# Will this change to a Trainium2 kernel pass its check?

The kernel runs 3 model parts in a row (unet, rnnt, qwen05) on the 8 cores of one Trainium2 chip. It is written with Tile and Bass and kept as a source tree under src/, which a build step joins into one file. The check builds it, runs it in the instruction-level simulator with the race detector on, and compares the outputs with a reference. The source before the change passes.

## The change

~~~diff
--- a/src/common/order.py
+++ b/src/common/order.py
@@ -19,14 +19,16 @@
         self.early = []
     def finished(self, line, n, *tensors):
         self.early.append((line, n, tensors))
-def look(k, name):
+def look(k, name, tensors):
     nc, t = k.nc, k.c.looks[name]
-    if name == "act":
-        nc.scalar.copy(t[0:1, 0:1], t[0:1, 4:5])
-    else:
-        (nc.vector if name == "dve" else nc.gpsimd).memset(t[0:1, 0:1], 0.0)
+    for out in [t, *tensors]:
+        at = out[0:1, out.shape[1] - 1 : out.shape[1]] if out is not t else t[0:1, 0:1]
+        if name == "act":
+            nc.scalar.copy(at, t[0:1, 4:5])
+        else:
+            (nc.vector if name == "dve" else nc.gpsimd).memset(at, 0.0)
 @contextmanager
-def section(k, **uses):
+def section(k, early={}, **uses):
     done, lines = {}, k.lines
     lines.early = []
     for name in uses:
@@ -34,7 +36,7 @@
     with k.tc.tile_critical(done=done):
         for name in sorted(set(uses) - {"pe"}) if "pe" in uses else ():
             uses[name] = [*uses[name], k.c.looks[name]]
-            look(k, name)
+            look(k, name, early.get(name, ()))
         yield lines
         for line, n, tensors in [(getattr(lines, e), getattr(lines, e).n, t) for e, t in uses.items()] + lines.early:
             done.setdefault((line.sem, n), []).extend(t[:] for t in tensors)
--- a/src/qwen05/norm.py
+++ b/src/qwen05/norm.py
@@ -44,7 +44,7 @@
     nc, v, n, twice = k.nc, k.nc.vector, work.w, slice(0, cf.C - cf.FIRST)
     psum = k.arena.over(2)
     pe = [rows, work.scaled, k.c.ident, *psum, *k.arena.over(cf.X)]
-    with order.section(k, act=[rows, work.sq, n], pe=pe, dve=[rows, work.sq, work.scaled, n, p.cols, *psum], pool=[n, k.c.neg_half]) as s:
+    with order.section(k, dict(pool=[n]), act=[rows, work.sq, n], pe=pe, dve=[rows, work.sq, work.scaled, n, p.cols, *psum], pool=[n, k.c.neg_half]) as s:
         s.act.up(nc.scalar.activation(out=work.sq[:, twice.stop :], in_=rows[:, twice.stop :], func=ACTF.Square, scale=cf.C**-0.5, accum_out=n[:, 0:1]))
         s.dve.up(v.scalar_tensor_tensor(out=work.sq[:, twice], in0=rows[:, twice], scalar=2.0 / cf.C, in1=rows[:, twice], op0=ALU.mult, op1=ALU.mult, accum_out=n[:, 1:2]))
         s.dve.wait(s.act, s.act.n)
--- a/src/rnnt/plan.py
+++ b/src/rnnt/plan.py
@@ -19,7 +19,7 @@
         group = lambda name, n=1: [put(f"r_{name}{g}", [128, n * len(tiles), 16], F32) for g, tiles in enumerate(GROUPS)]
         self.sig, self.cand, self.out, self.fc, self.ig = group("sig", 3), group("cand"), group("out"), group("fc"), group("ig")
         self.trail = put("r_trail", [128, 5, 64], BF16)
-        self.stats, self.mv, self.w = put("r_stats", [64, 2, 6], F32), put("r_mv", [64, 2], F32), put("r_w", [64, 4], F32)
+        self.stats, self.mv, self.w = put("r_stats", [64, 2, 6], F32), put("r_mv", [64, 2], F32), put("r_w", [64, 8], F32)
         self.hn, self.h = put("r_hn", [64, 640], BF16), put("r_h", [128, 5, 64], BF16)
         self.sq, self.scaled = put("r_sq", [64, 640], BF16), put("r_scaled", [64, 640], BF16)
         self.hid = put("r_hid", [128, 10, 64], BF16)
--- a/src/unet/norms.py
+++ b/src/unet/norms.py
@@ -14,15 +14,15 @@
     return [pair[0:80, b, 0 : cf.HALF] for b in range(2)]
 def send(k, p, n, beside=lambda: None):
     x = n % 2
-    k.x.gather([(cf.KT * x + t, out[:], p.h[x][t :: cf.KT, :]) for t, out in enumerate(p.every[x])], "R p t -> S (R p) t")
+    k.x.gather([(cf.KT * x + t, out[:], p.h[x][t :: cf.KT, 0 : cf.T]) for t, out in enumerate(p.every[x])], "R p t -> S (R p) t")
     beside()
     if cf.FILL[n]:
         fill.run(k, k.arena.pairs[2], p.zeros, cf.FILL[n])
-def open_section(k, p, source, turned=()):
+def open_section(k, p, source, h, turned=()):
     small = [*p.norm, *k.arena.over(*BANKS), k.c.groups, k.c.centers]
-    return order.section(k, pe=[*small, *turned], dve=[*small, *source], pool=[p.w, k.c.neg_half], act=[p.w, *source])
-def convolved(k, p, w, h, pair, n, x=None):
-    return open_section(k, p, [pair], [*conv.uses(w, h, pair)["pe"], p.pend[n], *([k.c.ident, x] if x else [])])
+    return order.section(k, dict(act=[h], pool=[p.w]), pe=[*small, *turned], dve=[*small, *source], pool=[p.w, k.c.neg_half], act=[p.w, *source])
+def convolved(k, p, w, h, pair, n, out, x=None):
+    return open_section(k, p, [pair], out, [*conv.uses(w, h, pair)["pe"], p.pend[n], *([k.c.ident, x] if x else [])])
 def normed(k, s, p, w, h, pair, n, out, gain, bias, func, x=None):
     groupnorm.center(k, k.arena.banks(BANKS[0]), p.pend[n][:], start=True, stop=False)
     for b, done in enumerate(conv.emit(k, s, w, h, pair, x)):
@@ -32,7 +32,7 @@
 def first(k, p):
     pair = k.arena.pairs[0]
     ps = turn.view(pair[:, 0, :], 80, cf.T)
-    with open_section(k, p, [pair, *p.pend], [*p.rows, k.c.ident]) as s:
+    with open_section(k, p, [pair, *p.pend], p.h[0], [*p.rows, k.c.ident]) as s:
         groupnorm.stats(k, s, halves(ps), p)
         s.dve.wait(s.dve, columns.to_columns(k, s, p.cols[:], [rows[:] for rows in p.rows], BANKS[0]))
         s.dve.up(k.nc.vector.tensor_add(p.pend[0][:], p.col["b_c1c"], p.col["time"]))
@@ -43,11 +43,11 @@
     with order.section(k, dve=[pair, p.x]) as s:
         s.dve.up(k.nc.vector.tensor_copy(p.x[:], ps))
 def second(k, p, pair):
-    with convolved(k, p, p.w1, p.every[0], pair, 0) as s:
+    with convolved(k, p, p.w1, p.every[0], pair, 0, p.h[1]) as s:
         normed(k, s, p, p.w1, p.every[0], pair, 0, p.h[1], "g_r2", "b_r2", ACTF.Silu)
     send(k, p, 1)
 def third(k, p, pair, beside):
-    with convolved(k, p, p.w2, p.every[1], pair, 1, p.x) as s:
+    with convolved(k, p, p.w2, p.every[1], pair, 1, p.h[0], p.x) as s:
         normed(k, s, p, p.w2, p.every[1], pair, 1, p.h[0], "g_at", "b_at", ACTF.Identity, p.x)
     send(k, p, 2, beside)
     with order.section(k, act=[pair, p.res, p.pend[2]]) as s:
--- a/src/unet/plan.py
+++ b/src/unet/plan.py
@@ -10,7 +10,7 @@
         self.yout = k.arena.region("unet out")("u_yout", [96, 640], BF16)
         put = k.arena.region("unet convs")
         self.w1, self.w2 = put("u_w1", [128, 3, 5, 80], BF16), put("u_w2", [128, 3, 5, 80], BF16)
-        second = put("u_h1", [80, 768], BF16)
+        second = put("u_h1", [80, 784], BF16)
         put = k.arena.region("unet work")
         self.xs = put("u_xs", [128, 6, 80], BF16)
         self.rows = [put(f"u_rows{i}", [n, 80], BF16) for i, n in enumerate(cf.SPLIT)]
@@ -19,7 +19,7 @@
         self.bq8, self.pend = put("u_bq8", [128, 2], F32), [put(f"u_pend{i}", [80, 1], F32) for i in range(3)]
         self.stats, self.w = put("u_stats", [80, 2, 6], F32), put("u_w", [80, 16], F32)
         self.x = put("u_x", [80, 768], BF16)
-        self.h = [put("u_h0", [80, 768], BF16), second]
+        self.h = [put("u_h0", [80, 784], BF16), second]
         gathers = (put, k.arena.region("unet gathers"))
         self.every = [[place(f"u_every{n}{t}", [128, 768], BF16) for t in range(5)] for n, place in enumerate(gathers)]
         self.res = put("u_res", [80, 8, 96], F32)
~~~

## Review

The diff changes look and section in src/common/order.py, so that an engine writes row 0 of a named tile's last column before the section yields. This look reads lines 1 to 60 of that file: what does section declare to Tile as done, what does look write, and what are the lines that up and wait count on?

~~~text
$ cat -n src/common/order.py | sed -n '1,60p'
1	from contextlib import contextmanager
2	class Line:
3	    def __init__(self, tc, engine, name):
4	        self.engine, self.sem, self.n = engine, tc.alloc_semaphore(name), 0
5	    def up(self, inst):
6	        inst.then_inc(self.sem, 1)
7	        self.n += 1
8	        return self.n
9	    def wait(self, other, n):
10	        if n > 0:
11	            self.engine.wait_ge(other.sem, n)
12	    def own(self):
13	        self.wait(self, self.n)
14	class Lines:
15	    def __init__(self, tc):
16	        nc = tc.nc
17	        self.pe, self.act, self.dve = Line(tc, nc.tensor, "pe"), Line(tc, nc.scalar, "act"), Line(tc, nc.vector, "dve")
18	        self.pool = Line(tc, nc.gpsimd, "pool")
19	        self.early = []
20	    def finished(self, line, n, *tensors):
21	        self.early.append((line, n, tensors))
22	def look(k, name):
23	    nc, t = k.nc, k.c.looks[name]
24	    if name == "act":
25	        nc.scalar.copy(t[0:1, 0:1], t[0:1, 4:5])
26	    else:
27	        (nc.vector if name == "dve" else nc.gpsimd).memset(t[0:1, 0:1], 0.0)
28	@contextmanager
29	def section(k, **uses):
30	    done, lines = {}, k.lines
31	    lines.early = []
32	    for name in uses:
33	        getattr(lines, name).n = 0
34	    with k.tc.tile_critical(done=done):
35	        for name in sorted(set(uses) - {"pe"}) if "pe" in uses else ():
36	            uses[name] = [*uses[name], k.c.looks[name]]
37	            look(k, name)
38	        yield lines
39	        for line, n, tensors in [(getattr(lines, e), getattr(lines, e).n, t) for e, t in uses.items()] + lines.early:
40	            done.setdefault((line.sem, n), []).extend(t[:] for t in tensors)
41	def joined(k, *stages):
42	    uses = {}
43	    for stage in stages:
44	        for line, tensors in stage.uses().items():
45	            uses[line] = uses.get(line, []) + tensors
46	    with section(k, **uses) as s:
47	        for stage in stages:
48	            stage.emit(s)
49	    for stage in stages:
50	        stage.send()
51	class Stage:
52	    def __init__(self, k):
53	        self.k = k
54	    def uses(self):
55	        return {}
56	    def send(self):
57	        pass
58	class Table(Stage):
59	    def __init__(self, k, func):
60	        self.k, self.func = k, func
~~~

Lines 34 to 40 of src/common/order.py show that section gives tile_critical a done table of tiles per semaphore count, and lines 22 to 27 show that look issues its instruction without up. The diff adds writes to p.h and p.w through open_section. This look reads src/unet/norms.py: who writes and reads p.h and p.w, and is p.h among the tiles declared?

~~~text
$ cat -n src/unet/norms.py | sed -n '1,60p'
1	from concourse import mybir
2	from src.common import columns
3	from src.common import fill
4	from src.common import groupnorm
5	from src.common import order
6	from src.common import turn
7	from src.unet import config as cf
8	from src.unet import conv
9	ACTF = mybir.ActivationFunctionType
10	BANKS = (2, 3)
11	def halves(t):
12	    return [t[:, 0 : cf.HALF], t[:, cf.HALF : cf.T]]
13	def banks(pair):
14	    return [pair[0:80, b, 0 : cf.HALF] for b in range(2)]
15	def send(k, p, n, beside=lambda: None):
16	    x = n % 2
17	    k.x.gather([(cf.KT * x + t, out[:], p.h[x][t :: cf.KT, :]) for t, out in enumerate(p.every[x])], "R p t -> S (R p) t")
18	    beside()
19	    if cf.FILL[n]:
20	        fill.run(k, k.arena.pairs[2], p.zeros, cf.FILL[n])
21	def open_section(k, p, source, turned=()):
22	    small = [*p.norm, *k.arena.over(*BANKS), k.c.groups, k.c.centers]
23	    return order.section(k, pe=[*small, *turned], dve=[*small, *source], pool=[p.w, k.c.neg_half], act=[p.w, *source])
24	def convolved(k, p, w, h, pair, n, x=None):
25	    return open_section(k, p, [pair], [*conv.uses(w, h, pair)["pe"], p.pend[n], *([k.c.ident, x] if x else [])])
26	def normed(k, s, p, w, h, pair, n, out, gain, bias, func, x=None):
27	    groupnorm.center(k, k.arena.banks(BANKS[0]), p.pend[n][:], start=True, stop=False)
28	    for b, done in enumerate(conv.emit(k, s, w, h, pair, x)):
29	        s.dve.wait(s.pe, done)
30	        groupnorm.stats(k, s, [banks(pair)[b]], p, b)
31	    groupnorm.run(k, s, banks(pair), out, halves(out), p, p.col[gain], p.col[bias], func, BANKS, pending=True)
32	def first(k, p):
33	    pair = k.arena.pairs[0]
34	    ps = turn.view(pair[:, 0, :], 80, cf.T)
35	    with open_section(k, p, [pair, *p.pend], [*p.rows, k.c.ident]) as s:
36	        groupnorm.stats(k, s, halves(ps), p)
37	        s.dve.wait(s.dve, columns.to_columns(k, s, p.cols[:], [rows[:] for rows in p.rows], BANKS[0]))
38	        s.dve.up(k.nc.vector.tensor_add(p.pend[0][:], p.col["b_c1c"], p.col["time"]))
39	        s.dve.up(k.nc.vector.tensor_copy(p.pend[1][:], p.col["b_c2c"]))
40	        s.dve.up(k.nc.vector.tensor_add(p.pend[2][:], p.col["b_c2c"], p.col["b_o"]))
41	        groupnorm.run(k, s, halves(ps), p.h[0], halves(p.h[0]), p, p.col["g_r1"], p.col["b_r1"], ACTF.Silu, BANKS)
42	    send(k, p, 0)
43	    with order.section(k, dve=[pair, p.x]) as s:
44	        s.dve.up(k.nc.vector.tensor_copy(p.x[:], ps))
45	def second(k, p, pair):
46	    with convolved(k, p, p.w1, p.every[0], pair, 0) as s:
47	        normed(k, s, p, p.w1, p.every[0], pair, 0, p.h[1], "g_r2", "b_r2", ACTF.Silu)
48	    send(k, p, 1)
49	def third(k, p, pair, beside):
50	    with convolved(k, p, p.w2, p.every[1], pair, 1, p.x) as s:
51	        normed(k, s, p, p.w2, p.every[1], pair, 1, p.h[0], "g_at", "b_at", ACTF.Identity, p.x)
52	    send(k, p, 2, beside)
53	    with order.section(k, act=[pair, p.res, p.pend[2]]) as s:
54	        for b, part in enumerate(banks(pair)):
55	            out = p.res[:].rearrange("c r (n s) -> c n r s", s=16)[:, 3 * b : 3 * b + 3, :, :]
56	            s.act.up(k.nc.scalar.activation(out=out, in_=part.rearrange("c (n r s) -> c n r s", n=3, s=16), func=ACTF.Identity, bias=p.pend[2][:], scale=1.0))
57	    k.x.scatter([(cf.RESID, p.resid_d[:, :], p.res[:])], "R c S t -> S (R c) t")
~~~

Lines 29 to 41 of src/unet/norms.py pass p.h whole as well as by halves to groupnorm.run, and no list in lines 21 to 25 names p.h. Line 23 gives p.w to pool and act, and p.norm to pe and dve. This look opens src/common/groupnorm.py: which columns of w are used, by which engines and after which waits, and what is done with the whole output?

~~~text
$ cat -n src/common/groupnorm.py | sed -n '1,70p'
1	from concourse import mybir
2	from src.common import roots
3	ALU = mybir.AluOpType
4	EPS = 1e-6
5	def stats(k, s, parts, t, first=0):
6	    for i, part in enumerate(parts):
7	        s.dve.up(k.nc.vector.bn_stats(out=t.stats[:, first + i, :], in_=part))
8	def center(k, ps, x, start, stop):
9	    return k.nc.tensor.matmul(ps[0:80, 0:1], lhsT=k.c.centers[:], rhs=x, start=start, stop=stop)
10	def run(k, s, parts, h, outs, t, gain, bias, func, banks, pending=False):
11	    nc, v, w, dve, (ps, ps2) = k.nc, k.nc.vector, t.w, s.dve, (k.arena.banks(n) for n in banks)
12	    def then(inst):
13	        dve.wait(dve, dve.up(inst))
14	    mean, var, shifted, scale, shift, square, spread, root, steep = (w[:, i : i + 1] for i in range(9))
15	    dev, spreads = ps[0:80, 0:1], ps2[0:80, 0:1]
16	    dve.own()
17	    s.pe.wait(dve, dve.up(v.bn_aggr(out=w[:, 0:2], in_=t.stats[:, 0 : len(parts), :])))
18	    dve.wait(s.pe, s.pe.up(center(k, ps, mean, start=not pending, stop=True)))
19	    nc.tensor.matmul(spreads, lhsT=k.c.groups[:], rhs=var, start=True, stop=False)
20	    s.pe.wait(dve, dve.up(v.tensor_scalar(out=square, in0=dev, scalar1=dev, scalar2=None, op0=ALU.mult)))
21	    done = s.pe.up(nc.tensor.matmul(spreads, lhsT=k.c.groups[:], rhs=square, start=False, stop=True))
22	    then(v.tensor_sub(shifted, mean, dev))
23	    dve.wait(s.pe, done)
24	    s.pool.wait(dve, dve.up(v.tensor_scalar(out=spread, in0=spreads, scalar1=EPS, scalar2=None, op0=ALU.add)))
25	    then(v.tensor_mul(steep, shifted, gain))
26	    dve.wait(s.pool, roots.inverse(k, s, root, spread))
27	    dve.up(v.scalar_tensor_tensor(out=shift, in0=steep, scalar=root, in1=bias, op0=ALU.mult, op1=ALU.subtract, reverse1=True))
28	    s.act.wait(dve, dve.up(v.tensor_mul(scale, root, gain)))
29	    if func == mybir.ActivationFunctionType.Identity:
30	        dve.own()
31	        last = dve.up(v.tensor_scalar(out=outs.pop(), in0=parts[-1], scalar1=scale, scalar2=shift, op0=ALU.mult, op1=ALU.add))
32	        s.finished(dve, last, h)
33	    for part, out in zip(parts, outs):
34	        n = s.act.up(nc.scalar.activation(out=out, in_=part, func=func, scale=scale, bias=shift))
35	    s.finished(s.act, n, h)
~~~

Lines 14 and 24 to 34 of src/common/groupnorm.py use w columns 0 to 8, write the halves of h on act and, for Identity, one half on dve, and name h only through finished. What waits a tile gets inside a critical section now decides. From tile_critical at line 34 of src/common/order.py: where is it explained or built in the docs?

~~~text
$ grep -rnE critical docs
(library or docs, not printed)
~~~

From line 34 of src/common/order.py: which lines of lib/concourse build a critical section and consume its done table?

~~~text
$ grep -rnE 'tile_critical|critical|done=|done\b.*dict' lib/concourse
(library or docs, not printed)
~~~

The docs search pointed to docs/trainium-docs/programming-models/02-tile.md, lines 118 to 155, for the body of a critical section, and the library search pointed to tile_critical in lib/concourse/tile_rust.pyi at line 849. From the docs page: which engines wait for which tiles with done given?

~~~text
$ cat -n docs/trainium-docs/programming-models/02-tile.md | sed -n '114,182p'
(library or docs, not printed)
~~~

The page, lines 118 and 153 to 172, leaves the order of a body's instructions among themselves to the kernel, has Tile, with done given, add the waits that a body instruction needs on what came before on its tensors, and takes tensors that alloc_sbuf_tensor_at put on shared bytes under different names as aliases; whether p.h is hand-placed is open. Still to be weighed are column collisions in w, n or h, moved bytes, and waits lost or cyclic. From the diff hunk in src/unet/plan.py: where do u_h0, u_h1 and u_w lie?

~~~text
$ cat -n src/unet/plan.py | sed -n '1,60p'
1	from src.common.arena import BF16, F32
2	from src.unet import config as cf
3	class Plan:
4	    def __init__(self, k):
5	        put = k.arena.region("unet weights")
6	        self.wqk, self.wk2, self.wq2 = (put(f"u_w{n}", [128, 5, 128], BF16) for n in ("qk", "k2", "q2"))
7	        self.wv, self.bv = put("u_wv", [128, 5, 192], BF16), put("u_bv", [128, 192], BF16)
8	        self.wo = put("u_wo", [128, 5, 640], BF16)
9	        self.y, self.yrows = put("u_y", [128, 5, 96], BF16), put("u_yrows", [96, 640], BF16)
10	        self.yout = k.arena.region("unet out")("u_yout", [96, 640], BF16)
11	        put = k.arena.region("unet convs")
12	        self.w1, self.w2 = put("u_w1", [128, 3, 5, 80], BF16), put("u_w2", [128, 3, 5, 80], BF16)
13	        second = put("u_h1", [80, 768], BF16)
14	        put = k.arena.region("unet work")
15	        self.xs = put("u_xs", [128, 6, 80], BF16)
16	        self.rows = [put(f"u_rows{i}", [n, 80], BF16) for i, n in enumerate(cf.SPLIT)]
17	        self.qrows = put("u_qrows", [3, 128], BF16)
18	        self.cols, self.qcols = put("u_cols", [80, 10], F32), put("u_qcols", [128, 3], F32)
19	        self.bq8, self.pend = put("u_bq8", [128, 2], F32), [put(f"u_pend{i}", [80, 1], F32) for i in range(3)]
20	        self.stats, self.w = put("u_stats", [80, 2, 6], F32), put("u_w", [80, 16], F32)
21	        self.x = put("u_x", [80, 768], BF16)
22	        self.h = [put("u_h0", [80, 768], BF16), second]
23	        gathers = (put, k.arena.region("unet gathers"))
24	        self.every = [[place(f"u_every{n}{t}", [128, 768], BF16) for t in range(5)] for n, place in enumerate(gathers)]
25	        self.res = put("u_res", [80, 8, 96], F32)
26	        self.mine = put("u_mine", [128, 5, 96], BF16)
27	        self.q, self.k = put("u_q", [64, 768], BF16), put("u_k", [64, 768], BF16)
28	        self.q2, self.k2, self.v = put("u_q2", [128, 96], BF16), put("u_k2", [128, 768], BF16), put("u_v", [128, 6, 192], BF16)
29	        self.p = [place(f"u_p{i}", [128, 768], BF16) for i, place in enumerate((put, put, k.arena.region("unet more")))]
30	        self.pt = [put(f"u_pt{i}", [128, 768], BF16) for i in range(2)]
31	        self.soft = put("u_soft", [128, 8, 4], F32)
32	        self.mix, self.last = [put(f"u_mix{t}", [128, 64], BF16) for t in range(6)], put("u_last", [96, 128], BF16)
33	        self.mixes, self.mixt = put("u_mixes", [96, 8, 64], BF16), put("u_mixt", [128, 5, 96], BF16)
34	        self.resid = put("u_resid", [128, 5, 96], F32)
35	        self.zeros = k.arena.region("zeros")("u_zeros", [128, 512], F32)
36	        k.nc.vector.memset(self.zeros[:], 0.0)
37	        self.slots = k.arena.region("unet slots")("u_slots", [96, 8, 640], BF16)
38	        self.resid_d = k.nc.dram_tensor("u_resid_d", [640, 96], F32)
39	        self.col = {n: self.cols[:, i : i + 1] for i, n in enumerate(cf.GAINS)}
40	        self.norm = [self.stats, self.w, self.cols]
41	        self.shared = [*self.every[0], *self.every[1], self.resid_d, self.mixes, self.slots]
~~~

Lines 11 to 34 of src/unet/plan.py put u_h1 last in region "unet convs" and u_h0 ahead of u_every0 to the end of "unet work", so 16 more BF16 columns lengthen both. From k.arena.region there: where do these regions start and end, which regions share their bytes, and what width is cf.T?

~~~text
$ grep -rnE 'def region|unet (convs|work|gathers|more|out|slots|weights)|alloc_sbuf_tensor_at|rnnt|\bT\b.*= |HALF\b.*= ' src
src/main.py:5:def tile_stack_unet_rnnt_qwen05_kernel(tc, ins, outs):
src/qwen05/config.py:1:T = 512
src/qwen05/config.py:4:HALF = 256
src/qwen05/plan.py:53:        out = k.arena.region("rnnt out")
src/qwen05/up.py:28:                made.append(s.pe.up(matmul.accumulate(k, ps[0:n, b, 0 : cf.HALF], terms, gate=m == b == 0)))
src/NAME:1:stack_unet_rnnt_qwen05
src/schedule.py:9:from src.rnnt import layer as rnnt_layer
src/schedule.py:10:from src.rnnt import load as rnnt_load
src/schedule.py:11:from src.rnnt import plan as rnnt_plan
src/schedule.py:17:    u, r, q = unet_plan.Plan(k), rnnt_plan.Plan(k), qwen_plan.Plan(k)
src/schedule.py:22:            send(unet_load.second(k, u) + [by_sp] + rnnt_load.w_in(k, r, 1, 2))
src/schedule.py:23:            beside(values + rnnt_load.first(k, r))
src/schedule.py:26:            rnnt_layer.prepare(k, r)
src/schedule.py:28:            send(rnnt_load.w_in(k, r, 2, 5))
src/schedule.py:31:            send(unet_load.fourth(k, u) + rnnt_load.second(k, r)[:1])
src/schedule.py:33:            send(rnnt_load.second(k, r)[1:] + rnnt_load.third(k, r))
src/schedule.py:35:        calls = rnnt_layer.ahead(k, r)
src/schedule.py:56:        send(unet_load.first(k, u) + rnnt_load.w_in(k, r, 0, 1))
src/schedule.py:65:        gates = rnnt_layer.steps(k, r, u.y, u.yrows, u.yout)
src/schedule.py:67:        send(qwen_load.gate(k, w[0], 0, 0, 3) + rnnt_load.fourth(k, r) + qwen_load.projections(k, w[0], 0) + qwen_load.gate(k, w[0], 0, 3), gates)
src/schedule.py:70:        rnnt_layer.mlp(k, r, u.yrows)
src/common/arena.py:10:    "unet out": (11.25, 12.5),
src/common/arena.py:11:    "unet weights": (12.5, 27.5),
src/common/arena.py:12:    "rnnt rows": (12.5, 15.25),
src/common/arena.py:14:    "rnnt weights": (27.5, 109),
src/common/arena.py:15:    "unet gathers": (54, 62),
src/common/arena.py:16:    "unet convs": (62, 68.5),
src/common/arena.py:21:    "unet work": (109, 145.5),
src/common/arena.py:22:    "rnnt work": (109, 141.5),
src/common/arena.py:23:    "rnnt vectors": (145.5, 151.5),
src/common/arena.py:24:    "rnnt state": (165.5, 166.25),
src/common/arena.py:25:    "rnnt out": (22.5, 27.5),
src/common/arena.py:26:    "unet slots": (151.75, 161.75),
src/common/arena.py:29:    "unet more": (164, 165.5),
src/common/arena.py:45:    def region(self, name):
src/common/arena.py:56:        return self.arena.nc.alloc_sbuf_tensor_at(name, list(shape), dtype, offset=self.arena.base + at)
src/rnnt/down.py:1:from src.rnnt import config as cf
src/rnnt/down.py:2:from src.rnnt import project
src/rnnt/first.py:4:from src.rnnt import config as cf
src/rnnt/first.py:5:from src.rnnt import lstm
(76 lines in all)
~~~

Lines 15, 16 and 21 of src/common/arena.py put "unet gathers" at 54 to 62, "unet convs" at 62 to 68.5 and "unet work" at 109 to 145.5, inside or upon the spans of "rnnt weights" (27.5 to 109) and "rnnt work"; cf.T for unet was not shown. This look reads on in src/common/arena.py: how are offsets rounded, what checks a region's end, and how are aliases made?

~~~text
$ cat -n src/common/arena.py | sed -n '1,75p'
1	from concourse import mybir
2	F32, BF16 = mybir.dt.float32, mybir.dt.bfloat16
3	BYTES = {F32: 4, BF16: 2}
4	BANK = 512
5	KB = 1024
6	SIZE = 207 * KB + 512
7	REGIONS = {
8	    "consts": (0, 1.75),
9	    "tables": (1.75, 11.25),
10	    "unet out": (11.25, 12.5),
11	    "unet weights": (12.5, 27.5),
12	    "rnnt rows": (12.5, 15.25),
13	    "qwen first": (15.25, 22.5),
14	    "rnnt weights": (27.5, 109),
15	    "unet gathers": (54, 62),
16	    "unet convs": (62, 68.5),
17	    "qwen weights 1": (27.5, 70.5),
18	    "qwen half 0": (70.75, 97.75),
19	    "qwen shared": (97.75, 109),
20	    "qwen half 1": (109, 141.5),
21	    "unet work": (109, 145.5),
22	    "rnnt work": (109, 141.5),
23	    "rnnt vectors": (145.5, 151.5),
24	    "rnnt state": (165.5, 166.25),
25	    "rnnt out": (22.5, 27.5),
26	    "unet slots": (151.75, 161.75),
27	    "qwen weights 0": (162, 205),
28	    "zeros": (162, 164),
29	    "unet more": (164, 165.5),
30	    "angles": (205, 207.5),
31	    "qwen slots": (162, 190),
32	}
33	class Arena:
34	    def __init__(self, tc):
35	        self.nc = tc.nc
36	        self.slab = self.nc.alloc_sbuf_tensor("arena", [128, SIZE], mybir.dt.uint8)
37	        self.base = self.nc.sbuf_base - SIZE
38	        sizes = {0: 2, 2: 1, 3: 1, 4: 2, 6: 2}
39	        self.psum = {n: self.nc.alloc_psum_tensor(f"banks{n}", [128, count, BANK], F32) for n, count in sizes.items()}
40	        self.pairs = {n // 2: self.psum[n] for n in (0, 4, 6)}
41	    def banks(self, n):
42	        return self.psum[n][:, 0, :] if n in self.psum else self.psum[n - 1][:, 1, :]
43	    def over(self, *banks):
44	        return [t for n, t in self.psum.items() if not banks or {n, n + t.shape[1] - 1} & set(banks)]
45	    def region(self, name):
46	        return Region(self, *(int(kb * KB) for kb in REGIONS[name]))
47	class Region:
48	    def __init__(self, arena, at, end):
49	        self.arena, self.at, self.end = arena, at, end
50	    def __call__(self, name, shape, dtype):
51	        size = BYTES[dtype]
52	        for n in shape[1:]:
53	            size *= n
54	        at, self.at = self.at, self.at + -(-size // 32) * 32
55	        assert at % 32 == 0 and self.at <= self.end, (name, self.at / KB, self.end / KB)
56	        return self.arena.nc.alloc_sbuf_tensor_at(name, list(shape), dtype, offset=self.arena.base + at)
~~~

Lines 45 to 56 of src/common/arena.py round each tile up to 32 bytes and assert the region's end, so r_w keeps its slot and u_h0 moves what follows it in "unet work" by 32 bytes. From the norm.py hunk: which columns of n and w are used, how wide is each tile handed in as w, who reads p.h, and what are cf.T and cf.SPLIT?

~~~text
$ grep -rnE '\bn\[:, |\bn = |n, twice|self\.w\b|\.h\[|\bp\.h\b|u\.h\b|^SPLIT|^T = |^T, |, T\b.* = |^HALF|SPLIT.* = |norm\.run\(|norm\.[a-z]+\(k|def inverse|uses\[name\]|section\(k, dict' src
src/qwen05/down.py:6:        self.k, self.h, self.w = k, h, w
src/qwen05/down.py:9:        return dict(pe=[h.hid, self.w.down, *psum], act=psum, dve=psum)
src/qwen05/down.py:11:        k, h, w = self.k, self.h, self.w
src/qwen05/down.py:18:                n = cf.HT[m][1]
src/qwen05/norm.py:14:        v, h, n = self.k.nc.vector, self.h, self.h.norm
src/qwen05/norm.py:29:            self.scaled = [(s.dve, s.dve.up(v.tensor_scalar_mul(h.h[:, 0 : cf.WIDE], h.x[0], scale[0])))]
src/qwen05/norm.py:30:            self.scaled.append((s.act, s.act.up(self.k.nc.scalar.activation(out=h.h[:, cf.WIDE :], in_=h.x[1], func=ACTF.Copy, scale=scale[1]))))
src/qwen05/norm.py:35:            s.dve.wait(s.pe, s.pe.up(turn.blocks(self.k, ps, [h.h[:, t * 128 : t * 128 + 128] for t in range(cf.KT)], cf.ROWS)))
src/qwen05/norm.py:44:    nc, v, n, twice = k.nc, k.nc.vector, work.w, slice(0, cf.C - cf.FIRST)
src/qwen05/norm.py:48:        s.act.up(nc.scalar.activation(out=work.sq[:, twice.stop :], in_=rows[:, twice.stop :], func=ACTF.Square, scale=cf.C**-0.5, accum_out=n[:, 0:1]))
src/qwen05/norm.py:49:        s.dve.up(v.scalar_tensor_tensor(out=work.sq[:, twice], in0=rows[:, twice], scalar=2.0 / cf.C, in1=rows[:, twice], op0=ALU.mult, op1=ALU.mult, accum_out=n[:, 1:2]))
src/qwen05/norm.py:52:        s.pool.wait(s.dve, s.dve.up(v.tensor_scalar(out=n[:, 2:3], in0=n[:, 0:1], scalar1=n[:, 1:2], scalar2=cf.EPS, op0=ALU.add, op1=ALU.add)))
src/qwen05/norm.py:58:        s.dve.wait(s.pool, roots.inverse(k, s, n[:, 3:4], n[:, 2:3]))
src/qwen05/norm.py:59:        s.pe.wait(s.dve, s.dve.up(v.tensor_scalar_mul(work.scaled[:], rows[:], n[:, 3:4])))
src/qwen05/config.py:1:T = 512
src/qwen05/config.py:4:HALF = 256
src/qwen05/project.py:13:        self.k, self.p, self.h, self.w = k, p, h, w
src/qwen05/project.py:15:        k, p, h, w = self.k, self.p, self.h, self.w
src/qwen05/project.py:20:        k, p, h, w = self.k, self.p, self.h, self.w
src/qwen05/mixed.py:7:        self.k, self.h, self.w = k, h, w
src/qwen05/mixed.py:10:        return dict(pe=[h.mixes, h.mixt, self.w.o, k.c.ident, *psum, h.bank], dve=[*psum, h.mixt])
src/qwen05/mixed.py:17:                w = self.w.o[:, r, b * cf.WIDE : (b + 1) * cf.WIDE]
src/qwen05/up.py:10:        self.k, self.p, self.h, self.w, self.tiles, self.norm = k, p, h, w, tiles, norm
src/qwen05/up.py:12:        k, p, h, w = self.k, self.p, self.h, self.w
src/qwen05/up.py:19:        k, p, h, w, norm = self.k, self.p, self.h, self.w, self.norm
src/qwen05/heads.py:6:        self.k, self.p, self.h, self.w, self.norm, self.behind = k, p, h, w, norm, behind
src/qwen05/heads.py:15:            out.append(attend.Item(q=q, keys=keys, shape=(1, 128 * (t + 1)), masked=True, values=values, bias=p.bv[:, self.w.layer, rows], out=h.mix[t % 2][:, rows]))
src/qwen05/heads.py:20:        parts = dict(pe=[h.q, self.w.v, *known, p.mask, k.c.ident, *p.p, *p.pt, *psum], act=[*psum, h.soft, *p.p, *p.pt], dve=[*psum, h.soft, *p.pt, p.bv])
src/qwen05/heads.py:35:        fill = (self.w.v[:].rearrange("p t c -> p (t c)"), cf.STEP_FILL)
src/schedule.py:73:        qwen_norm.first(k, q, r.yrows, r)
src/common/stream.py:12:    n = BYTES[load.tensor.dtype]
src/common/order.py:4:        self.engine, self.sem, self.n = engine, tc.alloc_semaphore(name), 0
src/common/order.py:33:        getattr(lines, name).n = 0
src/common/order.py:36:            uses[name] = [*uses[name], k.c.looks[name]]
src/common/roots.py:2:def inverse(k, s, out, x, at=0):
src/common/groupnorm.py:34:        n = s.act.up(nc.scalar.activation(out=out, in_=part, func=func, scale=scale, bias=shift))
src/common/attend.py:19:        n = step
src/common/attend.py:39:        n = step - lag
src/common/attend.py:54:        n = step - lag - 1
src/rnnt/first.py:18:                n = (hi - lo) * len(tiles)
(62 lines in all)
~~~

Lines 48 to 59 of src/qwen05/norm.py use n columns 0 to 3, and the one norm call listed, src/schedule.py line 73, hands in r, so column 7 of the widened r_w is free there; p.h readers and cf.SPLIT did not show. Who reads p.h, and what are T and SPLIT?

~~~text
$ grep -rnE '\bp\.h\b|\bu\.h\b|^(T|KT|SPLIT|HALF|GROUPS|T, .*) = |put\(f?"r_|put = .*rnnt|region\("rnnt|\bp\.w\b' src
src/qwen05/config.py:1:T = 512
src/qwen05/config.py:3:KT = 7
src/qwen05/config.py:4:HALF = 256
src/qwen05/plan.py:53:        out = k.arena.region("rnnt out")
src/common/exchange.py:2:GROUPS = [list(range(8))]
src/rnnt/config.py:2:HALF = 320
src/rnnt/config.py:3:KT = 5
src/rnnt/config.py:7:GROUPS = ((0, 1), (2, 3, 4))
src/rnnt/project.py:29:    return dict(pe=[p.w_o, p.trail, pair], act=[pair, p.w, p.hn], dve=[pair, p.stats, p.mv, p.w, p.hn], pool=[p.w, k.c.neg_half])
src/rnnt/project.py:37:    s.pool.wait(s.dve, s.dve.up(v.tensor_scalar(out=p.w[:, 0:1], in0=p.mv[:, 1:2], scalar1=cf.EPS, scalar2=None, op0=ALU.add)))
src/rnnt/project.py:38:    s.dve.wait(s.pool, roots.inverse(k, s, p.w[:, 1:2], p.w[:, 0:1]))
src/rnnt/project.py:40:        out=p.w[:, 2:3], in0=p.mv[:, 0:1], scalar1=p.w[:, 1:2], scalar2=-1.0, op0=ALU.mult, op1=ALU.mult)))
src/rnnt/project.py:41:    s.act.up(k.nc.scalar.activation(out=p.hn[:, COLS[1]], in_=outs[1], func=ACTF.Identity, scale=p.w[:, 1:2], bias=p.w[:, 2:3]))
src/rnnt/project.py:42:    s.dve.up(v.tensor_scalar(out=p.hn[:, COLS[0]], in0=outs[0], scalar1=p.mv[:, 0:1], scalar2=p.w[:, 1:2], op0=ALU.subtract, op1=ALU.mult))
src/rnnt/plan.py:6:        put = k.arena.region("rnnt weights")
src/rnnt/plan.py:7:        self.w_in, self.w_back = put("r_win", [128, 5, 2560], BF16), put("r_wback", [128, 5, 2560], BF16)
src/rnnt/plan.py:8:        self.w_o = put("r_wo", [128, 5, 640], BF16)
src/rnnt/plan.py:9:        self.w_up, self.w_down = put("r_wup", [128, 5, 1280], BF16), put("r_wdown", [128, 10, 640], BF16)
src/rnnt/plan.py:10:        put = k.arena.region("rnnt vectors")
src/rnnt/plan.py:11:        self.rows, self.cols = put("r_rows", [COUNT, 128], BF16), put("r_cols", [128, COUNT], F32)
src/rnnt/plan.py:12:        self.bias = put("r_bias", [64, 2, 640], BF16)
src/rnnt/plan.py:13:        self.hc = [put("r_h0", [16, 640], BF16), put("r_c0", [16, 640], BF16)]
src/rnnt/plan.py:14:        put = k.arena.region("rnnt rows")
src/rnnt/plan.py:15:        self.yrows = put("r_yrows", [64, 640], BF16)
src/rnnt/plan.py:16:        put = k.arena.region("rnnt work")
src/rnnt/plan.py:17:        state = k.arena.region("rnnt state")
src/rnnt/plan.py:19:        group = lambda name, n=1: [put(f"r_{name}{g}", [128, n * len(tiles), 16], F32) for g, tiles in enumerate(GROUPS)]
src/rnnt/plan.py:21:        self.trail = put("r_trail", [128, 5, 64], BF16)
src/rnnt/plan.py:22:        self.stats, self.mv, self.w = put("r_stats", [64, 2, 6], F32), put("r_mv", [64, 2], F32), put("r_w", [64, 4], F32)
src/rnnt/plan.py:23:        self.hn, self.h = put("r_hn", [64, 640], BF16), put("r_h", [128, 5, 64], BF16)
src/rnnt/plan.py:24:        self.sq, self.scaled = put("r_sq", [64, 640], BF16), put("r_scaled", [64, 640], BF16)
src/rnnt/plan.py:25:        self.hid = put("r_hid", [128, 10, 64], BF16)
src/rnnt/up.py:9:    return dict(pe=[p.hn, p.h, p.w_up, p.bias, k.c.ident, *psum], act=[p.cols, p.hid, *psum], dve=[p.cols, p.h, p.hid, *psum], pool=[])
src/rnnt/up.py:20:            out=p.h[:, t, :], in0=ps[:, t * n : t * n + n], scalar1=p.col["g_m"][:, t : t + 1], scalar2=p.col["b_m"][:, t : t + 1], op0=ALU.mult, op1=ALU.add))
src/rnnt/up.py:27:        mm = matmul.accumulate(k, ps, ((p.w_up[:, t, m * 128 : m * 128 + 128], p.h[:, t, :]) for t in range(cf.KT)))
src/unet/config.py:1:T = 768
src/unet/config.py:4:KT = 5
src/unet/config.py:5:HALF = 384
src/unet/config.py:12:SPLIT = (4, 6)
src/unet/norms.py:17:    k.x.gather([(cf.KT * x + t, out[:], p.h[x][t :: cf.KT, :]) for t, out in enumerate(p.every[x])], "R p t -> S (R p) t")
(44 lines in all)
~~~

src/unet/config.py has T 768 and SPLIT (4, 6); the gather at line 17 of src/unet/norms.py and the p.h arguments above are the uses shown of unet's p.h (p.h in src/rnnt is r_h), the list being cut at 40 of 44 lines. From the changed signatures and the pool write to w: who else calls open_section, convolved, section positionally or look, and what does roots.inverse write?

~~~text
$ grep -rnE 'open_section\(|convolved\(|norms\.[a-z_]+\(|\blook\(|section\(k, [^*a-z]|section\(k, [a-z_]+[,)]|\blooks\b|gpsimd\.(tensor|memset|activation|scalar|iota|affine)|roots\.inverse|def gather|neg_half' src
src/qwen05/norm.py:12:        return dict(pe=[h.h, k.c.ident, *psum], act=[h.bank, h.sq, h.norm, h.h], dve=[h.bank, h.norm, h.h, self.p.cols, *psum], pool=[h.norm, k.c.neg_half])
src/qwen05/norm.py:24:            self.rooted = roots.inverse(self.k, s, n[h.span, 3:4], n[h.span, 2:3], h.span.start)
src/qwen05/norm.py:47:    with order.section(k, act=[rows, work.sq, n], pe=pe, dve=[rows, work.sq, work.scaled, n, p.cols, *psum], pool=[n, k.c.neg_half]) as s:
src/qwen05/norm.py:58:        s.dve.wait(s.pool, roots.inverse(k, s, n[:, 3:4], n[:, 2:3]))
src/common/order.py:22:def look(k, name):
src/common/order.py:23:    nc, t = k.nc, k.c.looks[name]
src/common/order.py:36:            uses[name] = [*uses[name], k.c.looks[name]]
src/common/order.py:37:            look(k, name)
src/common/roots.py:3:    return s.pool.up(k.nc.gpsimd.tensor_tensor(out=out, in0=x, in1=k.c.neg_half[at : at + x.shape[0], :], op=mybir.AluOpType.pow))
src/common/consts.py:10:        self.neg_half = put("neg_half", [128, 1], F32)
src/common/consts.py:12:        self.looks = {name: put(f"look_{name}", [1, 8], F32) for name in ("act", "dve", "pool")}
src/common/consts.py:14:        for t in self.looks.values():
src/common/consts.py:17:        g.memset(self.neg_half[:], -0.5)
src/common/exchange.py:17:    def gather(self, moves, pattern, hold=False):
src/common/groupnorm.py:26:    dve.wait(s.pool, roots.inverse(k, s, root, spread))
src/common/kernel.py:22:            self.nc.sync.wait_ge(s.pool.sem, s.pool.up(self.nc.gpsimd.memset(self.c.scratch[:], 0.0)))
src/rnnt/project.py:29:    return dict(pe=[p.w_o, p.trail, pair], act=[pair, p.w, p.hn], dve=[pair, p.stats, p.mv, p.w, p.hn], pool=[p.w, k.c.neg_half])
src/rnnt/project.py:38:    s.dve.wait(s.pool, roots.inverse(k, s, p.w[:, 1:2], p.w[:, 0:1]))
src/unet/layer.py:8:    norms.first(k, p)
src/unet/layer.py:14:    norms.second(k, p, pairs[0])
src/unet/layer.py:16:    norms.third(k, p, pairs[3], lambda: during("norm3"))
src/unet/project.py:11:        s.pool.up(k.nc.gpsimd.tensor_copy(p.mine[:, t, :].rearrange("p (n r s) -> p n r s", r=1, s=16), src))
src/unet/norms.py:21:def open_section(k, p, source, turned=()):
src/unet/norms.py:23:    return order.section(k, pe=[*small, *turned], dve=[*small, *source], pool=[p.w, k.c.neg_half], act=[p.w, *source])
src/unet/norms.py:24:def convolved(k, p, w, h, pair, n, x=None):
src/unet/norms.py:25:    return open_section(k, p, [pair], [*conv.uses(w, h, pair)["pe"], p.pend[n], *([k.c.ident, x] if x else [])])
src/unet/norms.py:35:    with open_section(k, p, [pair, *p.pend], [*p.rows, k.c.ident]) as s:
src/unet/norms.py:46:    with convolved(k, p, p.w1, p.every[0], pair, 0) as s:
src/unet/norms.py:50:    with convolved(k, p, p.w2, p.every[1], pair, 1, p.x) as s:
~~~

The matches show that every caller of open_section and convolved lies in the changed src/unet/norms.py, that look is called at src/common/order.py line 37, and that src/common/roots.py line 3 writes its out column on pool. src/common/exchange.py, src/schedule.py and the consumers of r_wback stay unread. Does the changed kernel build, run without a race and match the reference?

## Verdict

1. The change adds unsignalled first writes: act on p.h column 783, pool on the last column of p.w or n. Previously look wrote only its private tile.
2. Collisions inside a section: groupnorm lines 14 to 34 use w columns 0 to 8, against column 15; qwen05/norm lines 48 to 59 use n columns 0 to 3, against column 7 of the widened r_w. The halves of h end at T = 768. These bytes are disjoint.
3. Completion: p.h stays listed through finished, groupnorm lines 32 and 35; act signals after its look, and roots line 3 signals on pool after its look. That a later signal covers the earlier write on one engine is likely, not read.
4. Lost waits: in third, dve also writes half of h[0]. With done given, Tile makes a body instruction wait on what came before on its tensors, so its overlap with the earlier gather likely keeps that wait. The gather now reads columns 0 to 767, so column 783 is not sent.
5. Memory: arena lines 54 to 55 round to 32 and assert the end. "unet convs" takes 2400 + 2400 + 1568 = 6368 of 6656 bytes; r_w stays within its 32 bytes. Tiles after u_h0 in "unet work" move 32 bytes.
6. Open: the schedule, so a cycle from the earlier alias waits, and exchange's use of the sliced source. The early waits concern work traced before, so a cycle is unlikely. The weight is on a pass.

Forecast: passes.

## The check

~~~text
tile_stack_unet_rnnt_qwen05.py: 47 modules, 1621 lines
Relative error of output 0 in the simulator: 2.669e-03
Relative error of output 1 in the simulator: 3.640e-03
Relative error of output 2 in the simulator: 4.242e-03
1 passed
~~~

## What the pass rests on

The changed kernel passed, with relative errors up to 4.242e-03. In third, lines 29 to 31 of src/common/groupnorm.py let dve write the last half of p.h[0], while the act look writes column 783, just outside it; no wait of dve on act stands in that file. From that pair: where does the library define the race detector and its rule for two engines' writes?

~~~text
$ grep -rnE 'RaceCondition|race_detect|RaceDetector|vector.?clock|happens.?before' lib/concourse
(library or docs, not printed)
~~~

The search pointed to lib/concourse/race_detector.pyi, class RaceDetector from line 112; its clock and RaceCondition names show, its rule for two engines does not, so that stays open. A wait of pe or dve on act could still order the two writes. normed calls conv.emit at line 28 of src/unet/norms.py: does src/unet/conv.py make pe or dve wait for act?

~~~text
$ cat -n src/unet/conv.py | sed -n '1,40p'
1	from src.unet import config as cf
2	def uses(w, h, pair):
3	    return dict(pe=[w, *h, pair])
4	def emit(k, s, w, h, pair, x=None):
5	    if x is not None:
6	        for b in range(2):
7	            k.nc.tensor.matmul(pair[0:80, b, 0 : cf.HALF], lhsT=k.c.ident[0:80, 0:80], rhs=x[:, b * cf.HALF : (b + 1) * cf.HALF], start=True, stop=False)
8	    parts = [(t, j, b) for t in range(cf.KT - 1) for j in (1, 0, 2) for b in range(2)] + [(cf.KT - 1, j, b) for b in range(2) for j in (1, 0, 2)]
9	    done = []
10	    for n, (t, j, b) in enumerate(parts):
11	        lo, hi = b * cf.HALF, b * cf.HALF + cf.HALF
12	        lo, hi = (max(lo, 1), hi) if j == 0 else (lo, min(hi, cf.T - 1)) if j == 2 else (lo, hi)
13	        out = pair[0:80, b, lo - b * cf.HALF : hi - b * cf.HALF]
14	        mm = k.nc.tensor.matmul(out, lhsT=w[:, j, t, :], rhs=h[t][:, lo + j - 1 : hi + j - 1], start=n < 2 and x is None, stop=(t, j) == (cf.KT - 1, 2))
15	        if n == 0:
16	            k.stream.open(mm)
17	        if (t, j) == (cf.KT - 1, 2):
18	            done.append(s.pe.up(mm))
19	    return done
~~~

The clock rule is still open from lib/concourse/race_detector.pyi, class RaceDetector at line 112. Does this stub say how two writes by different engines to shared bytes are judged, by the order that semaphores give or by the times at which they ran?

~~~text
$ cat -n lib/concourse/race_detector.pyi | sed -n '112,180p'
(library or docs, not printed)
~~~

src/unet/conv.py shows no wait on act, so pe and dve gain no order after the act look there; the stub lines 112 to 180 did not show the rule for two engines. The spare columns of u_h0 are then the choice that keeps act and dve apart in third. Does giving u_h0 its old width of 768 make the look's write collide with the dve half?

The width 784 of u_h0 guards the act look in third: it puts the look's write in column 783, outside columns 384 to 767 that dve writes at src/common/groupnorm.py line 31. With width 768 the look writes column 767 of row 0, inside that half. No wait of dve on act was found in src/common/groupnorm.py or src/unet/conv.py, and Tile adds none between two instructions of one body. The race detector should report two unordered writes to u_h0.

~~~diff
--- a/src/unet/plan.py
+++ b/src/unet/plan.py
@@ -19,7 +19,7 @@
         self.bq8, self.pend = put("u_bq8", [128, 2], F32), [put(f"u_pend{i}", [80, 1], F32) for i in range(3)]
         self.stats, self.w = put("u_stats", [80, 2, 6], F32), put("u_w", [80, 16], F32)
         self.x = put("u_x", [80, 768], BF16)
-        self.h = [put("u_h0", [80, 784], BF16), second]
+        self.h = [put("u_h0", [80, 768], BF16), second]
         gathers = (put, k.arena.region("unet gathers"))
         self.every = [[place(f"u_every{n}{t}", [128, 768], BF16) for t in range(5)] for n, place in enumerate(gathers)]
         self.res = put("u_res", [80, 8, 96], F32)
~~~

Likely a data race: RaceCondition on u_h0 in third, between the act copy of look in src/common/order.py and the dve tensor_scalar at src/common/groupnorm.py line 31, on row 0, column 767.

~~~text
tile_stack_unet_rnnt_qwen05.py: 47 modules, 1621 lines
E   concourse.bass_interp.WorkerRaceCondition: Worker process crashed during simulation: 1 (exit code 1), 2 (exit code 1), 3 (exit code 1), 4 (exit code 1), 5 (exit code 1), 6 (exit code 1), 7 (exit code 1), 8 (exit code 1)
E   Worker 1 raised bass_rust.RaceCondition: Single-core race (core 0)
E   WRITE(timed_kernel/u_h0_143) without proper synchronization with prior op WRITE(timed_kernel/u_h0_143) which is Activation instruction #10, but this WRITE is only synchronized with Activation instructions through #0.
E   Prior Instruction I-356 : ACT TensorCopy out=[dt.bfloat16@timed_kernel/u_h0_143_set+767:[[768, 1], [1, 1]]] in=[dt.float32@timed_kernel/look_act_100_set+4:[[8, 1], [1, 1]]]  layer=timed_kernel
E   Current Instruction I-392 : ACT Activation out=[dt.bfloat16@timed_kernel/u_h0_143_set+384:[[768, 80], [1, 384]]] in=[dt.bfloat16@banks0_set+384:[[2048, 80], [1, 384]], dt.float32@timed_kernel/u_w_141_set+4:[[16, 80], [1, 1]], dt.float32@timed_kernel/u_w_141_set+3:[[16, 80], [1, 1]], 0] func=ActivationFunctionType.Silu  update:S[act]++1 layer=timed_kernel
E   Prior WRITE AP: PhysicalAccessPattern(ap=[[768, 1], [1, 1]], offset=767, dtype=dt.bfloat16, dynamic_ap_info=None, memref='timed_kernel/u_h0_143', memsetref='timed_kernel/u_h0_143_set', shape_register=None, bass_ap=None)
E   Current WRITE AP: PhysicalAccessPattern(ap=[[768, 80], [1, 384]], offset=384, dtype=dt.bfloat16, dynamic_ap_info=None, memref='timed_kernel/u_h0_143', memsetref='timed_kernel/u_h0_143_set', shape_register=None, bass_ap=None)
E   Shadow view of prior WRITE:60
E   Shadow view of current WRITE:86
E   Prior Instruction Traceback:
E     File "test_sim_stack_unet_rnnt_qwen05.py", line 1161, in test_tile_stack_unet_rnnt_qwen05
E       _rtest()
E     File "test_sim_stack_unet_rnnt_qwen05.py", line 867, in test_tile_stack_unet_rnnt_qwen05
E       _ret = tile_stack_unet_rnnt_qwen05_kernel(tc, ins, outs)
E     File "src/main.py:6, in tile_stack_unet_rnnt_qwen05_kernel
E       schedule__run(tc, ins, outs)
E     File "src/schedule.py:62, in schedule__run
E       unet_layer__run(k, u, in_unet, ahead)
E     File "src/unet/layer.py:8, in unet_layer__run
E       unet_norms__first(k, p)
E     File "src/unet/norms.py:35, in unet_norms__first
E       with unet_norms__open_section(k, p, [pair, *p.pend], p.h[0], [*p.rows, k.c.ident]) as s:
E     File "lib/python3.13/contextlib.py", line 141, in __enter__
E     File "src/common/order.py:39, in common_order__section
E       common_order__look(k, name, early.get(name, ()))
E     File "src/common/order.py:27, in common_order__look
E       nc.scalar.copy(at, t[0:1, 4:5])
E   Current Instruction Traceback:
E     File "test_sim_stack_unet_rnnt_qwen05.py", line 1161, in test_tile_stack_unet_rnnt_qwen05
E       _rtest()
E     File "test_sim_stack_unet_rnnt_qwen05.py", line 867, in test_tile_stack_unet_rnnt_qwen05
E       _ret = tile_stack_unet_rnnt_qwen05_kernel(tc, ins, outs)
E     File "src/main.py:6, in tile_stack_unet_rnnt_qwen05_kernel
E       schedule__run(tc, ins, outs)
E     File "src/schedule.py:62, in schedule__run
E       unet_layer__run(k, u, in_unet, ahead)
E     File "src/unet/layer.py:8, in unet_layer__run
E       unet_norms__first(k, p)
E     File "src/unet/norms.py:41, in unet_norms__first
...
E     File "src/common/groupnorm.py:34, in common_groupnorm__run
E       n = s.act.up(nc.scalar.activation(out=out, in_=part, func=func, scale=scale, bias=shift))
E   caused by RuntimeError: in instruction I-392: OpDebugInfo(OpDebugInfoData { op_name: None, tensorizer_id: None, filename: Some("tile_stack_unet_rnnt_qwen05.py"), lineno: Some(1337), bass_funcname: Some("common_groupnorm__run"), kernel_name: Some("test_tile_stack_unet_rnnt_qwen05:timed_kernel"), 
E   (The other workers' errors are in this exception's `raised`, and on stderr.)
1 failed
~~~

## Why

In src/common/order.py, look now has act write row 0 of u_h0's last column without a signal. At width 784 that is column 783, outside columns 0 to 767 that src/common/groupnorm.py fills, and the check passed. Narrowing u_h0 alone to 768 brought RaceCondition: the look's write at column 767 met the act write of columns 384 to 767. The runs isolate neither third nor the widths of u_h1 and r_w.

The try slipped in placing the pair in third, between act and dve. The reported pair lay in first, both writes on act; the later was synchronized with Activation instructions only through #0, and the look was #10.

In these runs, look's unsignalled write held on bytes that no later instruction of its section wrote, and failed where a later act write covered them unsynchronized.

Read before the verdict: src/common/order.py:1-60, src/unet/norms.py:1-60, src/common/groupnorm.py:1-70, docs/trainium-docs/programming-models/02-tile.md:114-182, src/unet/plan.py:1-60, src/common/arena.py:1-75.
